# Will this change to a Trainium2 kernel pass its check?

The kernel runs 3 model parts in a row (pe, gru, lumina) on the 8 cores of one Trainium2 chip. It is written with Tile and Bass and kept as a source tree under src/, which a build step joins into one file. The check builds it, runs it in the instruction-level simulator with the race detector on, and compares the outputs with a reference. The source before the change passes.

## The change

~~~diff
--- a/src/common/consts.py
+++ b/src/common/consts.py
@@ -3,7 +3,7 @@
 from src.common.names import ALU, BF, F32, P
 ROWS = (
     ("k_mats", 0, (P, 4, P), BF, "start", "end"),
-    ("k_minus", 1024, (P, P), F32, "start", "end"),
+    ("k_minus", 1024, (P, P), BF, "start", "end"),
     ("k_neghalf", 3200, (P, 1), F32, "start", "end"),
     ("k_eps", 3232, (P, 4), F32, "start", "end"),
 )
@@ -19,7 +19,7 @@
 def load(k, batch):
     nc, sb = k.nc, k.sb
     packed = nc.inline_tensor(tables(), name="const_tables")
-    minus = nc.inline_tensor((-np.eye(P)).astype(np.float32), name="const_minus")
+    minus = nc.inline_tensor((-np.eye(P)).astype(ml_dtypes.bfloat16), name="const_minus")
     batch.load(nc.scalar, sb.k_mats[:, :, :].rearrange("p a b -> p (a b)"), packed[:, :])
     batch.load(nc.scalar, sb.k_minus[:, :], minus[:, :])
     nc.gpsimd.memset(sb.k_neghalf[:, :], -0.5)
--- a/src/common/rope.py
+++ b/src/common/rope.py
@@ -23,25 +23,19 @@
             cols = ps[:, 4 * i * P : (4 * i + angles.shape[1]) * P]
             self.copied = k.act.mark(nc.scalar.copy(out, cols.rearrange("p (t c b) -> p t c b", c=8, b=16)))
 class Turn:
-    cos = sin = done = turned = None
-def rotate(k, raw, raw_mark, n, cos, sin, bank, bank_free, t1, t2, before, outs, adder):
+    turned = sin = done = None
+def rotate(k, raw, raw_mark, n, cos, sin, bank, bank_free, t1, t2, outs):
     nc, sb, r = k.nc, k.sb, Turn()
-    r.adder = adder
     ps = sb.bank(bank)[:, 0:n]
-    for line in (k.pe, k.pool):
-        line.after(*raw_mark)
+    k.pe.after(*raw_mark)
     k.pe.after(*bank_free)
     r.turned = k.pe.mark(nc.tensor.matmul(ps, lhsT=sb.k_turn[:, :], rhs=raw, start=True, stop=True))
-    if before:
-        k.pool.after(before.adder, before.done)
-        k.dve.after(before.adder, before.done)
-    r.cos = k.pool.mark(nc.gpsimd.tensor_mul(t1, raw, cos))
+    k.dve.after(*raw_mark)
+    nc.vector.tensor_mul(t1, raw, cos)
     k.dve.after(k.pe, r.turned)
-    r.sin = k.dve.mark(nc.vector.tensor_mul(t2, ps, sin))
-    adder.after(k.pool, r.cos)
-    adder.after(k.dve, r.sin)
+    r.sin = k.dve.chain(nc.vector.tensor_mul(t2, ps, sin))
     for rows, dst in outs:
-        inst = adder.e.tensor_tensor(out=dst, in0=t1[rows], in1=t2[rows], op=ALU.add)
-        r.done = k.pool.chain(inst) if adder is k.pool else k.dve.mark(inst)
+        inst = nc.vector.tensor_tensor(out=dst, in0=t1[rows], in1=t2[rows], op=ALU.add)
+    r.done = k.dve.mark(inst)
     return r
 
--- a/src/lumina/mod.py
+++ b/src/lumina/mod.py
@@ -22,8 +22,8 @@
     for c in range(KC):
         inst = nc.tensor.matmul(sb.bank(BANK)[:, j : j + 1], lhsT=w[:, c, at * P : (at + 1) * P], rhs=sb.l_silu[:, c : c + 1], start=(c == 0), stop=(c == KC - 1))
     return inst
-def columns(k, silu, first, count):
-    for j in range(first, first + count):
+def columns(k, silu, blocks):
+    for j in blocks:
         inst = chunk(k, j, silu)
     return k.pe.mark(inst)
 def send(k, mark):
--- a/src/lumina/plan.py
+++ b/src/lumina/plan.py
@@ -42,7 +42,7 @@
     ("l_PT", V0 + 35328, (P, 3, 2, 256), BF, "l_att", "l_att"),
     ("l_lnr", V0 + 38400, (P, 2, 256), F32, "l_att", "l_att"),
     ("l_rl", V0 + 40448, (P, 2, 256), F32, "l_att", "l_att"),
-    ("l_m2", V0 + 42496, (P, 6), F32, "l_att", "l_att"),
+    ("l_m2", V0 + 42496, (P, 6), BF, "l_att", "l_att"),
     ("l_mix", V0 + 42528, (P, 2, 256), BF, "l_att", "l_wo"),
     ("l_send", V0 + 43552, (P, 8, 12, 32), BF, "l_wo", "l_down"),
     ("l_x2", V0 + 18432, (P, 12, 32), F32, "l_wo", "l_down"),
--- a/src/lumina/project.py
+++ b/src/lumina/project.py
@@ -58,6 +58,6 @@
         if i == 1:
             v = values(k, 1, h)
         k.dve.after(k.act, tables)
-        turns[i] = rope.rotate(k, sb.l_qg[:, i], (k.dve, normed[i]), TOKENS, sb.l_cosT[:, :], sb.l_sinT[:, :], i, (k.dve, normed[i]), sb.l_t1[:, i], sb.l_t2[:, i], None, plan[i][1], k.dve)
+        turns[i] = rope.rotate(k, sb.l_qg[:, i], (k.dve, normed[i]), TOKENS, sb.l_cosT[:, :], sb.l_sinT[:, :], i, (k.dve, normed[i]), sb.l_t1[:, i], sb.l_t2[:, i], plan[i][1])
     return turns, v
 
--- a/src/pe/attention.py
+++ b/src/pe/attention.py
@@ -60,11 +60,7 @@
         k.x.scatter(f"mix{j}", sb.pe_mixall[:, :, own : own + each], sb.pe_mix[:, :, own : own + each])
 def run(k, p):
     s = State()
-    last = len(CHUNKS) - 1
-    for i in range(len(CHUNKS)):
-        for which in range(2):
-            k.pe.after(p.turns[i, which].adder, p.turns[i, which].done)
-    k.pe.after(k.dve, p.values[last])
+    k.pe.after(k.dve, p.values[len(CHUNKS) - 1])
     k.pe.after(k.pool, p.blank)
     tables.use(k, tables.ATTENTION)
     maxes = [call for job in JOBS for call in max_units(k, s, job)]
--- a/src/pe/first.py
+++ b/src/pe/first.py
@@ -3,7 +3,7 @@
 from src.pe.config import CHUNKS, TILES, columns
 LAST = {3: 0, 7: 1, 9: 2}
 ROTATE = {8: 0, 10: 1, 12: 2}
-ANGLES = {6: 0, 9: 1, 11: 2}
+ANGLES = {5: 0, 7: 1, 8: 2}
 IDLE = {1: 3, 2: 3, 3: 3, 7: 2, 9: 2}
 def blank(k):
     nc, sb = k.nc, k.sb
@@ -41,7 +41,7 @@
             angles.add(k, [(sb.pe_angn[:, a, c[0] : c[0] + c[1]], columns(out, c)) for a, out in enumerate((sb.pe_cosT, sb.pe_sinT))])
         i = ROTATE.get(t)
         if i is not None:
-            project.turn(k, p, i, CHUNKS[i], angles.copied, k.dve if i == 2 else k.pool)
+            project.turn(k, p, i, CHUNKS[i], angles.copied)
             project.values(k, p, i, CHUNKS[i], marks[i][2], bias)
         i = LAST.get(t - 1)
         if i is not None:
--- a/src/pe/layer.py
+++ b/src/pe/layer.py
@@ -29,8 +29,7 @@
     for key, out, in_ in (*load.output_weights(k), *load.up_weights(k), *load.down_weights(k)[:4]):
         k.stream.push(key, out, in_)
     projected = first.run(k, loads)
-    for which in range(2):
-        k.sp.after(projected.turns[2, which].adder, projected.turns[2, which].done)
+    k.sp.after(k.dve, projected.turns[2, 1].done)
     load.own_rows(k, loads.own)
     for key, out, in_ in load.down_weights(k)[4:]:
         k.stream.push(key, out, in_, [(k.dve, k.norms.rows[TILES - 1])])
@@ -47,12 +46,14 @@
     def idle(i):
         if i == 0:
             k.pe.after(k.dve, s.divided[2, 1])
-            k.mod = mod.columns(k, silu, 0, 9)
+            mod.columns(k, silu, (6, 7))
+            warm(k, 6, 4)
         else:
-            warm(k, 6, 8)
-            mod.send(k, k.mod)
+            k.mod = mod.columns(k, silu, (8, 0, 1, 2, 3, 4, 5))
+            warm(k, 6, 4)
     h2 = output.run(k, x_mark, s, idle)
     tables.use(k, tables.GELU)
+    mod.send(k, k.mod)
     act, x2_mark = mlp.up(k, h2)
     tables.use(k, tables.GATES)
     for line in (k.act, k.dve):
--- a/src/pe/plan.py
+++ b/src/pe/plan.py
@@ -27,7 +27,7 @@
     ("pe_PT0", A0, (P, 10, 512), BF, "att", "att"),
     ("pe_PT1", A0 + 10240, (P, 10, 512), BF, "att", "att"),
     ("pe_m2", A0 + 20480, (P, 2, 4, 2), F32, "att", "att"),
-    ("pe_m1", A0 + 20608, (P, 2, 4), F32, "att", "att"),
+    ("pe_m1", A0 + 20608, (P, 2, 4), BF, "att", "att"),
     ("pe_ln", A0 + 20672, (P, 512), F32, "att", "att"),
     ("pe_rl", A0 + 22720, (P, 512), F32, "att", "att"),
     ("pe_mix", A0 + 24768, (P, 8, 160), BF, "att", "wo"),
--- a/src/pe/project.py
+++ b/src/pe/project.py
@@ -53,23 +53,21 @@
     for which, bank in enumerate((BANK_Q, BANK_K)):
         k.act.after(k.pe, marks[which])
         before = s.turns.get((i - 1, which))
-        if before:
-            k.act.after(k.pool, before.cos)
+        k.act.after(k.dve, before.sin if before else None)
         s.raw[i, which] = k.act.mark(
             k.nc.scalar.activation(out=k.sb.pe_qb[:, which, 0:n], in_=k.sb.bank(bank)[:, 0:n], func=ACT.Identity, bias=k.sb.v_cqk[:, which : which + 1], scale=1.0)
         )
-def turn(k, s, i, chunk, tables, adder):
+def turn(k, s, i, chunk, tables):
     sb = k.sb
     _, _, t0, n, _, _ = chunk
     cols = slice(t0, t0 + n)
-    k.pool.after(k.act, tables)
     k.dve.after(k.act, tables)
     for which, dst in enumerate((sb.pe_qa, sb.pe_ka)):
         outs = [(slice(0, 64), dst[0:64, 0, cols]), (slice(64, 128), dst[0:64, 1, cols])]
         before = s.turns.get((i - 1, which))
         s.turns[i, which] = rope.rotate(
             k, sb.pe_qb[:, which, 0:n], (k.act, s.raw[i, which]), n, sb.pe_cosT[:, cols], sb.pe_sinT[:, cols], BANKS_TURN[which],
-            (k.dve, before.sin if before else None), sb.pe_t1[:, which, 0:n], sb.pe_t2[:, which, 0:n], before, outs, adder,
+            (k.dve, before.sin if before else None), sb.pe_t1[:, which, 0:n], sb.pe_t2[:, which, 0:n], outs,
         )
 def values(k, s, i, chunk, mark, bias):
     nc, sb = k.nc, k.sb
~~~

## Review

The diff moves mod.send out of idle to a place after output.run and tables.use, and splits mod.columns into lists of blocks. Starting from these names and BANK in the lumina/mod.py hunk: where are mod.columns, mod.send, k.mod, warm and the BANK constants defined and called across the source?

~~~text
$ grep -rnE 'mod\.(send|columns|chunk|finish|\w+)\(|k\.mod\b|def warm|warm\(|BANKS?(_\w+)? *=|BANKS?(_\w+)?, |sb\.bank\(' src
src/pe/first.py:25:    norm.turn(k, n, 0, (0, 1), project.BANK_SPARE, 10)
src/pe/first.py:34:            norm.turn(k, n, t - 1, (0, 1), project.BANK_SPARE, IDLE.get(t - 1, 0))
src/pe/norm.py:33:    warm(k, spare, idle)
src/pe/output.py:4:BANKS = (0, 1, 2, 3)
src/pe/output.py:5:BANKS_NORM = (4, 5)
src/pe/output.py:34:        ps = sb.bank(BANKS[m % 4])[:, 0:OWN]
src/pe/output.py:48:        sb.k_eps[:, 0:1], BANKS_NORM, sb.pe_h2[:, :, :], lambda i: vectors.col(k, "pe_g_m", i), lambda i: vectors.col(k, "pe_b_m", i), idle,
src/pe/layer.py:41:    silu = mod.condition(k, (k.pool, k.cols))
src/pe/layer.py:43:    warm(k, 5, 12)
src/pe/layer.py:50:            k.mod = mod.columns(k, silu, 0, 9)
src/pe/layer.py:52:            warm(k, 6, 8)
src/pe/layer.py:53:            mod.send(k, k.mod)
src/pe/mlp.py:6:BANKS = (0, 1, 2, 3, 6, 7, 4, 5)
src/pe/mlp.py:7:BANKS_ROWS = (4, 7)
src/pe/mlp.py:14:        ps = sb.bank(BANKS[j % 8])[:, 0:OWN]
src/pe/mlp.py:31:        ps = sb.bank(BANKS[m % 4])[:, 0:OWN]
src/pe/project.py:4:BANK_Q, BANK_K, BANKS_TURN, BANK_V, BANK_SPARE = 2, 3, (4, 5), 6, 7
src/pe/project.py:9:    ps, pv = sb.bank(BANK_Q), sb.bank(BANK_K)[:, 0:P]
src/pe/project.py:38:    for which, bank in enumerate((BANK_Q, BANK_K)):
src/pe/project.py:39:        ps = sb.bank(bank)[:, 0:n]
src/pe/project.py:44:    ps = sb.bank(BANK_V)[:, 0:n]
src/pe/project.py:53:    for which, bank in enumerate((BANK_Q, BANK_K)):
src/pe/project.py:59:            k.nc.scalar.activation(out=k.sb.pe_qb[:, which, 0:n], in_=k.sb.bank(bank)[:, 0:n], func=ACT.Identity, bias=k.sb.v_cqk[:, which : which + 1], scale=1.0)
src/pe/project.py:77:    ps = sb.bank(BANK_V)[:, 0:n].rearrange("p (t f) -> p t f", f=P)
src/pe/attention.py:5:BANKS_MAX, BANKS_SCORE, BANKS_OUT = (0, 2), (4, 5), (6, 7)
src/pe/attention.py:41:    s.weighed[j, h, t] = softmax.value_unit(k, sb.bank(BANKS_OUT[h])[:, 0:n], sb.pe_va[:, t, h * P : h * P + P], probs[:, t, 0:n], s.scored[job, t], t == 0, t == TILES - 1)
src/pe/attention.py:48:    k.act.chain(softmax.log(k, sb.pe_ln[mine, 0:n], sb.bank(BANKS_OUT[h])[sums, 0:n]))
src/pe/attention.py:54:    src = sb.bank(BANKS_OUT[h])[mine, 0:n].rearrange("p (c w) -> p c w", w=each)
src/gru/output.py:6:    ps = sb.bank(bank, 2)[0:n]
src/gru/state.py:3:BANK_A, BANK_B = 5, 6
src/gru/steps.py:5:BANKS_A, BANKS_B, BANK_SPARE = (0, 1), (2, 3), 7
src/gru/steps.py:28:    products(k, sb.g_xT[:, :, s], sb.g_w_in, "r", sb.bank(BANKS_A[s % 2]), True, sb.g_b_in[:, :])
src/gru/steps.py:32:    return products(k, sb.g_xT[:, :, s], sb.g_w_in, "z n", sb.bank(BANKS_B[s % 2]), True, sb.g_b_in[:, :])
src/gru/steps.py:37:    g.copied[s] = k.act.mark(k.nc.scalar.copy(sb.g_xn[:, s % 2], sb.bank(BANKS_B[s % 2])[:, EACH : 2 * EACH]))
src/gru/steps.py:42:    first = products(k, h, sb.g_w_back, "r n", sb.bank(BANKS_A[s % 2]), False)
src/gru/steps.py:44:    return first, products(k, h, sb.g_w_back, "z", sb.bank(BANKS_B[s % 2]), False)
src/gru/steps.py:47:    a, b = sb.bank(BANKS_A[s % 2]), sb.bank(BANKS_B[s % 2])
src/gru/steps.py:89:            warm(k, BANK_SPARE, 9)
src/common/norm.py:7:    ps = k.sb.bank(bank)[:, 0:n]
src/common/norm.py:15:    m = k.act.mark(nc.scalar.activation(out=ln, in_=k.sb.bank(bank)[:, 0:n], func=ACT.Ln, scale=1.0 / width, bias=eps))
(84 lines in all)
~~~

The grep put columns and send calls in pe/layer.py only among the lines shown (40 of 84), and BANKS of pe/mlp.py line 6 runs over banks 0,1,2,3,6,7,4,5. The BANK constant of lumina/mod.py was not among them. Which bank do the modulation columns use, what does send wait for, and what does it copy and mark?

~~~text
$ cat -n src/lumina/mod.py | sed -n '1,60p'
1	from src.common import vectors
2	from src.common.names import ACT, P
3	from src.lumina.config import GAIN_A, GAIN_M, KC
4	BANK = 7
5	def vector(k, which, c=0, count=1):
6	    at = KC * which + c
7	    return k.sb.l_mod[:, :, :].rearrange("p r j -> p (r j)")[:, at : at + count]
8	def condition(k, cols):
9	    nc, sb = k.nc, k.sb
10	    cond = vectors.col(k, "lumina_cond", 0, KC)
11	    k.act.after(*cols)
12	    k.pool.after(*cols)
13	    k.pool.after(k.act, k.act.mark(nc.scalar.activation(out=sb.l_th[:, :], in_=cond, func=ACT.Tanh, scale=0.5)))
14	    k.pool.chain(nc.gpsimd.tensor_mul(sb.l_c0[:, :], sb.l_th[:, :], cond))
15	    k.pool.chain(nc.gpsimd.tensor_add(sb.l_c0[:, :], sb.l_c0[:, :], cond))
16	    return k.pool.mark(nc.gpsimd.tensor_scalar_mul(sb.l_silu[:, :], sb.l_c0[:, :], 0.5))
17	def chunk(k, j, silu):
18	    nc, sb = k.nc, k.sb
19	    w, key, at = (sb.l_w_mod0, "l_mod1", j) if j < 6 else (sb.l_w_mod1, "l_mod0", j - 6) if j < 8 else (sb.l_w_mod2, "l_mod2", 0)
20	    k.pe.after(k.pool, silu)
21	    k.stream.wait(k.pe, key)
22	    for c in range(KC):
23	        inst = nc.tensor.matmul(sb.bank(BANK)[:, j : j + 1], lhsT=w[:, c, at * P : (at + 1) * P], rhs=sb.l_silu[:, c : c + 1], start=(c == 0), stop=(c == KC - 1))
24	    return inst
25	def columns(k, silu, first, count):
26	    for j in range(first, first + count):
27	        inst = chunk(k, j, silu)
28	    return k.pe.mark(inst)
29	def send(k, mark):
30	    nc, sb = k.nc, k.sb
31	    k.dve.after(k.pe, mark)
32	    k.pool.after(k.dve, k.dve.mark(nc.vector.tensor_add(sb.l_modown[:, :], sb.bank(BANK)[:, 0:9], vectors.col(k, "lumina_b_mod", 0, 9))))
33	    k.x.gather("mod", sb.l_mod[:, :, :], sb.l_modown[:, :])
34	def gains(k):
35	    nc, sb = k.nc, k.sb
36	    k.x.arrived(k.dve, "mod")
37	    nc.vector.tensor_scalar_add(sb.l_g1[:, :], vector(k, GAIN_A, 0, KC), 1.0)
38	    return k.dve.mark(nc.vector.tensor_scalar_add(sb.l_g2[:, :], vector(k, GAIN_M, 0, KC), 1.0))
~~~

lumina/mod.py puts the nine columns in bank 7 (line 4); send (lines 29-33) lets DVE read bank 7 after a PE mark, and gather follows on Pool. Column 6 and 7 wait for key l_mod0, 8 for l_mod2, 0 to 5 for l_mod1. Following the layer.py hunk: in which order do idle, send, warm, mlp.up and the stream pushes stand?

~~~text
$ cat -n src/pe/layer.py | sed -n '1,75p'
1	from src.common import consts, tables, vectors
2	from src.common.lines import Batch
3	from src.common.warm import warm
4	from src.gru import layer as gru_layer
5	from src.lumina import layer as lumina_layer
6	from src.lumina import load as lumina_load
7	from src.lumina import mod
8	from src.pe import attention, first, load, mlp, output, project
9	from src.pe.config import TILES
10	class Loads:
11	    def __init__(self, k):
12	        tc = k.tc
13	        self.early, self.late, self.consts, self.qkv = (Batch(tc, n) for n in ("early", "late", "consts", "qkv"))
14	        self.angles, self.own = Batch(tc, "angles"), Batch(tc, "own")
15	        self.x = [Batch(tc, f"x{t}") for t in range(TILES)]
16	def start(k):
17	    loads = Loads(k)
18	    load.x_tiles(k, loads.x)
19	    consts.load(k, loads.consts)
20	    load.projection_weights(k, loads.qkv)
21	    vectors.load_early(k, loads.early)
22	    load.angles(k, loads.angles)
23	    vectors.load_late(k, loads.late)
24	    return loads
25	def run(k):
26	    nc, sb = k.nc, k.sb
27	    loads = start(k)
28	    loads.x[TILES - 1].done(k.sp)
29	    for key, out, in_ in (*load.output_weights(k), *load.up_weights(k), *load.down_weights(k)[:4]):
30	        k.stream.push(key, out, in_)
31	    projected = first.run(k, loads)
32	    for which in range(2):
33	        k.sp.after(projected.turns[2, which].adder, projected.turns[2, which].done)
34	    load.own_rows(k, loads.own)
35	    for key, out, in_ in load.down_weights(k)[4:]:
36	        k.stream.push(key, out, in_, [(k.dve, k.norms.rows[TILES - 1])])
37	    for key, out, in_ in lumina_load.mod_weights(k)[:1]:
38	        k.stream.push(key, out, in_, [(k.pe, projected.last)])
39	    k.pe.after(k.act, projected.angles)
40	    k.cols = vectors.turn(k, loads.late, project.BANK_SPARE)
41	    silu = mod.condition(k, (k.pool, k.cols))
42	    s = attention.run(k, projected)
43	    warm(k, 5, 12)
44	    x_mark = output.own_transposed(k, loads.own, (2, 3), (s.max_ring.read[s.max_ring.count - 1],) * 2)
45	    for key, out, in_ in lumina_load.mod_weights(k)[1:]:
46	        k.stream.push(key, out, in_, [(k.dve, x_mark)])
47	    def idle(i):
48	        if i == 0:
49	            k.pe.after(k.dve, s.divided[2, 1])
50	            k.mod = mod.columns(k, silu, 0, 9)
51	        else:
52	            warm(k, 6, 8)
53	            mod.send(k, k.mod)
54	    h2 = output.run(k, x_mark, s, idle)
55	    tables.use(k, tables.GELU)
56	    act, x2_mark = mlp.up(k, h2)
57	    tables.use(k, tables.GATES)
58	    for line in (k.act, k.dve):
59	        k.x.departed(line, k.x.sent)
60	    gru_layer.prefetch(k)
61	    lumina_layer.prefetch_early(k)
62	    entry = gru_layer.Entry(k, gru_layer.small_loads(k, [(k.pe, k.wo_done)]))
63	    return mlp.down(k, act, x2_mark, entry.chunk), entry
~~~

The same results named BANKS of pe/mlp.py line 6, which includes bank 7, the bank of the modulation columns (lumina/mod.py line 4). Following that bank number: which of the blocks in up take bank 7, and what does the PE wait for before writing it, now that send stands immediately before mlp.up in the diff?

~~~text
$ cat -n src/pe/mlp.py | sed -n '1,60p'
1	from src.common import vectors
2	from src.common.names import ACT, ALU, P
3	from src.pe.config import HIDDEN, KC, OWN
4	from src.pe.plan import DN_HEAD
5	HC = HIDDEN // P
6	BANKS = (0, 1, 2, 3, 6, 7, 4, 5)
7	BANKS_ROWS = (4, 7)
8	def up(k, ready):
9	    nc, sb = k.nc, k.sb
10	    act = {}
11	    for line, mark in ready:
12	        k.pe.after(line, mark)
13	    for j in range(HC):
14	        ps = sb.bank(BANKS[j % 8])[:, 0:OWN]
15	        if j % 4 == 0:
16	            k.stream.wait(k.pe, f"w_up{j // 4}")
17	        k.pe.after(k.act, act.get(j - 8))
18	        for c in range(KC):
19	            inst = nc.tensor.matmul(ps, lhsT=sb.w_up[:, j // 4, c, (j % 4) * P : (j % 4 + 1) * P], rhs=sb.pe_h2[:, c], start=(c == 0), stop=(c == KC - 1))
20	        k.act.after(k.pe, k.pe.mark(inst))
21	        act[j] = k.act.mark(nc.scalar.activation(out=sb.pe_hid[:, j], in_=ps, func=ACT.Gelu_apprx_tanh, bias=vectors.col(k, "pe_b_up", j), scale=1.0))
22	        if j % 4 == 3:
23	            k.up_done[j // 4] = k.pe.n
24	    bias = sb.v_bdls[:, :].unsqueeze(2).broadcast_to([P, KC, OWN])
25	    k.dve.after(*ready[0])
26	    return act, k.dve.mark(nc.vector.tensor_tensor(out=sb.pe_x2[:, :, :], in0=sb.pe_x2[:, :, :], in1=bias, op=ALU.add))
27	def down(k, act, x2_mark, follow):
28	    nc, sb = k.nc, k.sb
29	    y = {}
30	    for m in range(KC):
31	        ps = sb.bank(BANKS[m % 4])[:, 0:OWN]
32	        k.pe.after(k.act, act[24 + m % 4])
33	        k.pe.after(k.dve, y.get(m - 4))
34	        for j in range(HC):
35	            if m == 0:
36	                k.pe.after(k.act, act[j])
37	                if j % 4 == 0:
38	                    k.stream.wait(k.pe, f"w_dn{j // 4}")
39	            w = sb.w_dn[:, j] if j < DN_HEAD else sb.w_dn_tail[:, j - DN_HEAD]
40	            inst = nc.tensor.matmul(ps, lhsT=w[:, m * P : (m + 1) * P], rhs=sb.pe_hid[:, j], start=(j == 0), stop=(j == HC - 1))
41	        k.dve.after(k.pe, k.pe.mark(inst))
42	        k.dve.after(k.dve, x2_mark)
43	        y[m] = k.dve.mark(
44	            nc.vector.scalar_tensor_tensor(out=sb.pe_y0[:, m], in0=ps, scalar=vectors.col(k, "pe_ls_m", m), in1=sb.pe_x2[:, m], op0=ALU.mult, op1=ALU.add)
45	        )
46	        follow(m, y[m])
47	    k.down_done = k.pe.n
48	    return y
49	def rows(k, y):
50	    nc, sb = k.nc, k.sb
51	    a, b = sb.bank_bf(BANKS_ROWS[0]), sb.bank_bf(BANKS_ROWS[1])[0:32]
52	    for m in range(KC):
53	        k.pe.after(k.dve, y[m])
54	        nc.tensor.transpose(a[:, m * P : (m + 1) * P], sb.pe_y0[:, m, 0:P], sb.k_ident[:, :])
55	        inst = nc.tensor.transpose(b[:, m * P : (m + 1) * P], sb.pe_y0[:, m, P:OWN], sb.k_ident[:, :])
56	    turned = k.pe.mark(inst)
57	    k.act.after(k.pe, turned)
58	    k.dve.after(k.pe, turned)
59	    wide = k.act.mark(nc.scalar.copy(sb.pe_y0n[:, 0], a))
60	    return wide, k.dve.mark(nc.vector.tensor_copy(sb.pe_y0n[0:32, 1], b))
~~~

mlp.up writes bank 7 first at j equal to 5 (line 14), with waits on ready, on w_up keys and on act.get(j - 8), which is empty below 8. In layer.py send now stands after output.run. Following h2, the ready list: which marks does output.run return, and where does idle run within it?

~~~text
$ cat -n src/pe/output.py | sed -n '1,60p'
1	from src.common import norm, vectors
2	from src.common.names import ALU, P
3	from src.pe.config import EPS, KC, OWN, WIDTH
4	BANKS = (0, 1, 2, 3)
5	BANKS_NORM = (4, 5)
6	def own_transposed(k, batch, banks, free):
7	    nc, sb = k.nc, k.sb
8	    batch.done(k.pe)
9	    for half in range(2):
10	        ps = sb.bank_bf(banks[half])[:, 0 : 4 * OWN].rearrange("p (k t) -> p k t", k=4)
11	        k.pe.after(*free[half])
12	        for i in range(4):
13	            c = 4 * half + i
14	            nc.tensor.transpose(ps[:, i, 0:P], sb.pe_xo[:, 0, c * P : (c + 1) * P], sb.k_ident[:, :])
15	            inst = nc.tensor.transpose(ps[:, i, P:OWN], sb.pe_xo[0:32, 1, c * P : (c + 1) * P], sb.k_ident[0:32, 0:32])
16	        k.dve.after(k.pe, k.pe.mark(inst))
17	        mark = k.dve.mark(nc.vector.tensor_copy(sb.pe_xT[:, 4 * half : 4 * half + 4], ps))
18	    return mark
19	def run(k, x_mark, attention, idle):
20	    nc, sb = k.nc, k.sb
21	    bias = sb.v_bols[:, :].unsqueeze(2).broadcast_to([P, KC, OWN])
22	    k.dve.after(k.dve, x_mark)
23	    k.dve.after(k.pool, k.cols)
24	    for h in range(2):
25	        k.dve.after(k.pe, attention.weighed[2, h, 9])
26	    added = k.dve.mark(nc.vector.tensor_tensor(out=sb.pe_x2[:, :, :], in0=sb.pe_xT[:, :, :], in1=bias, op=ALU.add))
27	    for j in range(3):
28	        k.x.arrived(k.pe, f"mix{j}")
29	    for i in range(2):
30	        k.stream.wait(k.pe, f"w_o{i}")
31	    k.pe.after(k.dve, x_mark)
32	    read, parts = {}, []
33	    for m in range(KC):
34	        ps = sb.bank(BANKS[m % 4])[:, 0:OWN]
35	        k.pe.after(k.dve, read.get(m - 4))
36	        for r in range(KC):
37	            inst = nc.tensor.matmul(ps, lhsT=sb.w_o[:, r, m * P : (m + 1) * P], rhs=sb.pe_mixall[:, r], start=(r == 0), stop=(r == KC - 1))
38	        k.dve.after(k.pe, k.pe.mark(inst))
39	        k.dve.after(k.dve, added)
40	        read[m] = k.dve.mark(
41	            nc.vector.scalar_tensor_tensor(out=sb.pe_x2[:, m], in0=ps, scalar=vectors.col(k, "pe_ls_a", m), in1=sb.pe_x2[:, m], op0=ALU.mult, op1=ALU.add)
42	        )
43	        k.act.after(k.dve, read[m])
44	        parts.append((sb.pe_x2b[:, m], k.act, k.act.mark(nc.scalar.copy(sb.pe_x2b[:, m], sb.pe_x2[:, m]))))
45	    k.wo_done = k.pe.n
46	    return norm.feature_norm(
47	        k, sb.pe_x2[:, :, :], read[KC - 1], parts, sb.pe_c[:, :, :], sb.pe_sq[:, :, :], sb.pe_rstd[:, 1], sb.pe_rstd[:, 0], KC, OWN, WIDTH,
48	        sb.k_eps[:, 0:1], BANKS_NORM, sb.pe_h2[:, :, :], lambda i: vectors.col(k, "pe_g_m", i), lambda i: vectors.col(k, "pe_b_m", i), idle,
49	    )
~~~

The grep named common/norm.py lines 7 and 15, and pe/output.py line 48 passes idle and BANKS_NORM on to a norm. Following that argument: when are idle(0) and idle(1) called, which engines write the normalized tile, and which marks come back for mlp.up to wait on?

~~~text
$ cat -n src/common/norm.py | sed -n '1,60p'
1	from src.common.names import ACT, ALU, P
2	def affine(k, line, out, x, scale, shift):
3	    if line is k.act:
4	        return line.mark(k.nc.scalar.activation(out=out, in_=x, func=ACT.Identity, scale=scale, bias=shift))
5	    return line.mark(k.nc.vector.tensor_scalar(out=out, in0=x, scalar1=scale, scalar2=shift, op0=ALU.mult, op1=ALU.add))
6	def sums(k, parts, bank, n):
7	    ps = k.sb.bank(bank)[:, 0:n]
8	    for i, (part, line, mark) in enumerate(parts):
9	        k.pe.after(line, mark)
10	        inst = k.nc.tensor.matmul(ps, lhsT=k.sb.k_ones[:, :], rhs=part, start=(i == 0), stop=(i == len(parts) - 1))
11	    return k.pe.mark(inst)
12	def root(k, bank, n, mark, width, eps, ln, rstd):
13	    nc = k.nc
14	    k.act.after(k.pe, mark)
15	    m = k.act.mark(nc.scalar.activation(out=ln, in_=k.sb.bank(bank)[:, 0:n], func=ACT.Ln, scale=1.0 / width, bias=eps))
16	    k.act.after(k.act, m)
17	    m = k.act.mark(nc.scalar.activation(out=rstd, in_=ln, func=ACT.Exp, scale=-0.5))
18	    return m
19	def feature_norm(k, x, x_mark, parts, c, sq, ln, rstd, chunks, n, width, eps, banks, out, gain, bias, idle=None):
20	    nc, sb = k.nc, k.sb
21	    total = sums(k, parts, banks[0], n)
22	    mean = sb.bank(banks[0])[:, 0:n].unsqueeze(1).broadcast_to([P, chunks, n])
23	    k.dve.after(k.pe, total)
24	    k.dve.after(k.dve, x_mark)
25	    centred = k.dve.mark(nc.vector.scalar_tensor_tensor(out=c, in0=mean, scalar=-1.0 / width, in1=x, op0=ALU.mult, op1=ALU.add))
26	    if idle:
27	        idle(0)
28	    k.act.after(k.dve, centred)
29	    half = chunks // 2
30	    squares = []
31	    for a, b in ((0, half), (half, chunks)):
32	        m = k.act.mark(nc.scalar.activation(out=sq[:, a:b], in_=c[:, a:b], func=ACT.Square))
33	        squares += [(sq[:, i], k.act, m) for i in range(a, b)]
34	    total = sums(k, squares, banks[1], n)
35	    if idle:
36	        idle(1)
37	    m = root(k, banks[1], n, total, width, eps, ln, rstd)
38	    k.dve.after(k.act, m)
39	    k.dve.after(k.dve, centred)
40	    m = k.dve.chain(nc.vector.tensor_mul(c, c, rstd.unsqueeze(1).broadcast_to([P, chunks, n])))
41	    k.act.after(k.dve, m)
42	    marks = [(line, affine(k, line, out[:, i], c[:, i], gain(i), bias(i))) for i, line in ((i, (k.dve, k.act)[i % 2]) for i in range(chunks))]
43	    return marks[-2:]
~~~

norm.feature_norm returns the marks of its last two affine operations, DVE and ACT (lines 42-43), so with send after output.run the bank 7 read stands behind the DVE mark in ready. Hazards: bank 7 overwritten in up, DVE chain order in rope, BF tiles, stream key order. Where are mark, after, chain, bank, and the stream methods defined?

~~~text
$ grep -rnE 'class |def (mark|after|chain|bank|bank_bf|wait|push|use|gather|arrived|departed|warm|done|scatter)\(' src/common
src/common/warm.py:1:def warm(k, bank, count):
src/common/arena.py:16:class Arena:
src/common/arena.py:31:    def bank(self, first, count=1):
src/common/arena.py:33:    def bank_bf(self, first, count=1):
src/common/lines.py:1:class Line:
src/common/lines.py:7:    def mark(self, inst):
src/common/lines.py:11:    def chain(self, inst):
src/common/lines.py:15:    def after(self, line, value):
src/common/lines.py:19:class Batch:
src/common/lines.py:26:    def done(self, line):
src/common/stream.py:2:class Stream:
src/common/stream.py:8:    def push(self, key, out, in_, free=()):
src/common/stream.py:17:    def wait(self, line, key):
src/common/tables.py:5:def use(k, name):
src/common/results.py:2:class Rows:
src/common/results.py:11:    def arrived(self, k, line):
src/common/rope.py:2:class Tables:
src/common/rope.py:25:class Turn:
src/common/exchange.py:1:class Exchange:
src/common/exchange.py:14:    def gather(self, key, dst, src, behind=None):
src/common/exchange.py:16:    def scatter(self, key, dst, src, behind=None):
src/common/exchange.py:18:    def arrived(self, line, key):
src/common/exchange.py:23:    def departed(self, line, sent):
src/common/softmax.py:2:class Pass:
~~~

The grep put Line in common/lines.py lines 1-18 with Batch behind it, Arena.bank in arena.py line 31 and Stream.wait in stream.py line 17. What does mark count, does after add only an explicit wait, and what does chain make the engine wait for?

~~~text
$ cat -n src/common/lines.py | sed -n '1,35p'
1	class Line:
2	    def __init__(self, tc, engine, name):
3	        self.e, self.name = engine, name
4	        self.sem = tc.alloc_semaphore(f"line_{name}")
5	        self.n = 0
6	        self.seen = {}
7	    def mark(self, inst):
8	        inst.then_inc(self.sem, 1)
9	        self.n += 1
10	        return self.n
11	    def chain(self, inst):
12	        value = self.mark(inst)
13	        self.after(self, value)
14	        return value
15	    def after(self, line, value):
16	        if value and self.seen.get(line.name, 0) < value:
17	            self.e.wait_ge(line.sem, value)
18	            self.seen[line.name] = value
19	class Batch:
20	    def __init__(self, tc, name):
21	        self.name, self.sem, self.n = name, tc.alloc_semaphore(f"batch_{name}"), 0
22	    def load(self, engine, out, in_):
23	        engine.dma_start(out=out, in_=in_).then_inc(self.sem, 16)
24	        self.n += 16
25	        return self
26	    def done(self, line):
27	        if line.seen.get(self.name, 0) < self.n:
28	            line.e.wait_ge(self.sem, self.n)
29	            line.seen[self.name] = self.n
~~~

The same grep put bank and bank_bf at common/arena.py lines 31 and 33. The bank 7 hazard also depends on whether Tile itself adds a wait between these two accesses. Is bank a view of one plain PSUM allocation?

~~~text
$ cat -n src/common/arena.py | sed -n '1,45p'
1	from src.common.names import BF, F32, P
2	FIRST, END = 16512, 229344
3	BANK = 512
4	STAGES = ("start", "qkv", "att", "wo", "up", "down", "gru", "gru_out", "l_in", "l_qkv", "l_att", "l_wo", "l_ff", "l_down", "end")
5	WIDTH = {BF: 2, F32: 4}
6	def row_bytes(shape, dtype):
7	    n = WIDTH[dtype]
8	    for d in shape[1:]:
9	        n *= d
10	    return n
11	def clash(a, b):
12	    (_, at_a, shape_a, type_a, from_a, to_a), (_, at_b, shape_b, type_b, from_b, to_b) = a, b
13	    bytes_meet = at_a < at_b + row_bytes(shape_b, type_b) and at_b < at_a + row_bytes(shape_a, type_a)
14	    stage = STAGES.index
15	    return bytes_meet and stage(from_a) <= stage(to_b) and stage(from_b) <= stage(to_a)
16	class Arena:
17	    def __init__(self, nc, rows):
18	        self.rows = list(rows)
19	        for i, a in enumerate(self.rows):
20	            assert a[1] % 32 == 0 and FIRST + a[1] + row_bytes(a[2], a[3]) <= END, a
21	            for b in self.rows[:i]:
22	                assert not clash(a, b), (a, b)
23	        self._whole = {}
24	        for name, at, shape, dtype, _, _ in self.rows:
25	            self._whole[name] = nc.alloc_sbuf_tensor_at(name, list(shape), dtype, offset=FIRST + at)
26	            setattr(self, name, self._whole[name])
27	        self._psum = nc.alloc_psum_tensor("psum_banks", [P, 8 * BANK], F32)
28	    def whole(self, names):
29	        shapes = {name: shape for name, _, shape, _, _, _ in self.rows}
30	        return [*(self._whole[n][tuple(slice(None) for _ in shapes[n])] for n in names), self._psum[:, :]]
31	    def bank(self, first, count=1):
32	        return self._psum[:, first * BANK : (first + count) * BANK]
33	    def bank_bf(self, first, count=1):
34	        return self.bank(first, count).bitcast(BF)
~~~

The same grep put Stream.push and Stream.wait at common/stream.py lines 8 and 17. The new order of columns takes 6, 7, 8 and then 0 to 5, so PE waits for l_mod0, l_mod2, l_mod1. Does wait count one shared queue, or a count per key, and can a late key hold up an earlier one?

~~~text
$ cat -n src/common/stream.py | sed -n '1,30p'
1	LANES = 6
2	class Stream:
3	    def __init__(self, tc, sp):
4	        self.sp = sp
5	        self.sems = [tc.alloc_semaphore(f"stream_{i}") for i in range(LANES)]
6	        self.count = 0
7	        self.at = {}
8	    def push(self, key, out, in_, free=()):
9	        i, lane = self.count, self.count % LANES
10	        if i >= LANES:
11	            self.sp.e.wait_ge(self.sems[lane], 16 * (i // LANES))
12	        for line, mark in free:
13	            self.sp.after(line, mark)
14	        self.sp.e.dma_start(out=out, in_=in_).then_inc(self.sems[lane], 16)
15	        self.at[key] = i
16	        self.count += 1
17	    def wait(self, line, key):
18	        i = self.at[key]
19	        lane, value = i % LANES, 16 * (i // LANES + 1)
20	        name = f"stream_{lane}"
21	        if line.seen.get(name, 0) < value:
22	            line.e.wait_ge(self.sems[lane], value)
23	            line.seen[name] = value
~~~

Line.after adds only explicit waits, chain waits on its own mark, PSUM is one tensor here (arena.py line 27), and stream waits count per lane. Still open: who else uses Turn.cos or adder, and who uses the tiles turned BF and k_minus?

~~~text
$ grep -rnE 'k_minus|pe_m1|l_m2\b|\.adder|\.cos\b|rotate\(|def use|load_table|^ +self\.(sp|pool|e|k|tc)\b|\.e\.(wait|dma)|def gather|self\._?send\(' src
src/main.py:13:        self.tc, self.nc, self.ins, self.outs = tc, tc.nc, ins, outs
src/main.py:17:        self.pool, self.sp = Line(tc, nc.gpsimd, "pool"), Line(tc, nc.sync, "sp")
src/pe/layer.py:33:        k.sp.after(projected.turns[2, which].adder, projected.turns[2, which].done)
src/pe/project.py:57:            k.act.after(k.pool, before.cos)
src/pe/project.py:70:        s.turns[i, which] = rope.rotate(
src/pe/plan.py:30:    ("pe_m1", A0 + 20608, (P, 2, 4), F32, "att", "att"),
src/pe/attention.py:22:        m = sb.pe_m1[:, h, 0:tiles]
src/pe/attention.py:66:            k.pe.after(p.turns[i, which].adder, p.turns[i, which].done)
src/gru/layer.py:18:        self.k, self.g, self.small, self.spread = k, steps.Steps(), small, None
src/common/lines.py:3:        self.e, self.name = engine, name
src/common/lines.py:17:            self.e.wait_ge(line.sem, value)
src/common/lines.py:28:            line.e.wait_ge(self.sem, self.n)
src/common/stream.py:4:        self.sp = sp
src/common/stream.py:11:            self.sp.e.wait_ge(self.sems[lane], 16 * (i // LANES))
src/common/stream.py:13:            self.sp.after(line, mark)
src/common/stream.py:14:        self.sp.e.dma_start(out=out, in_=in_).then_inc(self.sems[lane], 16)
src/common/stream.py:22:            line.e.wait_ge(self.sems[lane], value)
src/common/tables.py:5:def use(k, name):
src/common/consts.py:6:    ("k_minus", 1024, (P, P), F32, "start", "end"),
src/common/consts.py:24:    batch.load(nc.scalar, sb.k_minus[:, :], minus[:, :])
src/common/rope.py:27:def rotate(k, raw, raw_mark, n, cos, sin, bank, bank_free, t1, t2, before, outs, adder):
src/common/rope.py:29:    r.adder = adder
src/common/rope.py:36:        k.pool.after(before.adder, before.done)
src/common/rope.py:37:        k.dve.after(before.adder, before.done)
src/common/rope.py:38:    r.cos = k.pool.mark(nc.gpsimd.tensor_mul(t1, raw, cos))
src/common/rope.py:41:    adder.after(k.pool, r.cos)
src/common/exchange.py:3:        self.tc, self.nc = tc, nc
src/common/exchange.py:14:    def gather(self, key, dst, src, behind=None):
src/common/exchange.py:15:        return self.send(key, dst, src, behind, repeat="R p f -> S p R f")
src/common/exchange.py:17:        return self.send(key, dst, src, behind, rearrange="R p S f -> S p R f")
src/common/exchange.py:21:            line.e.wait_ge(sem, value)
src/common/exchange.py:25:            line.e.wait_ge(self.left, sent)
src/common/softmax.py:27:        inst = nc.tensor.matmul(ps[:, i * P : (i + 1) * P], lhsT=m[:, i : i + 1], rhs=k.sb.k_minus[:, :], start=True, stop=True)
src/lumina/layer.py:13:        self.k, self.batch, self.angles = k, enter.load_angles(k), None
src/lumina/layer.py:16:        self.k.pe.after(self.k.act, self.angles)
src/lumina/project.py:61:        turns[i] = rope.rotate(k, sb.l_qg[:, i], (k.dve, normed[i]), TOKENS, sb.l_cosT[:, :], sb.l_sinT[:, :], i, (k.dve, normed[i]), sb.l_t1[:, i], sb.l_t2[:, i], None, plan[i][1], k.dve)
src/lumina/plan.py:45:    ("l_m2", V0 + 42496, (P, 6), F32, "l_att", "l_att"),
src/lumina/plan.py:61:    "k_mats", "k_eps", "k_minus", "v_cols", "pe_y0", "g_w_o", "g_hC", "g_b_o", "g_y1", "l_mod", "l_g1", "l_g2", "l_nall", "l_hT", "l_cosT", "l_sinT",
src/lumina/plan.py:62:    "l_sq", "l_rs", "l_ln", "l_qg", "l_t1", "l_t2", "l_qa", "l_ka", "l_va", "l_PT", "l_lnr", "l_rl", "l_m2", "l_mix", "l_send", "l_recv", "l_w_qkv",
src/lumina/attention.py:15:        maxima[h] = k.dve.mark(nc.vector.reduce_max(out=sb.l_m2[:, 2 * h : 2 * h + 2], in_=ps.rearrange("p (t n) -> p t n", t=TILES), axis=AXIS.X))
(41 lines in all)
~~~

The grep (40 of 41 lines) showed pe_m1 at attention.py line 22 and k_minus at softmax.py line 27, and reads of Turn.cos and adder in files the diff rewrites; tables.use has its def but no body shown. For the bank 7 hazard: does gather, through send in common/exchange.py, add any wait for PE?

~~~text
$ cat -n src/common/exchange.py | sed -n '1,40p'
1	class Exchange:
2	    def __init__(self, tc, nc):
3	        self.tc, self.nc = tc, nc
4	        self.left, self.sent = tc.alloc_semaphore("exchange_left"), 0
5	        self.came = {}
6	    def send(self, key, dst, src, behind=None, **pattern):
7	        if behind:
8	            self.arrived(*behind)
9	        sem = self.tc.alloc_semaphore(f"came_{key}")
10	        self.nc.gpsimd.remote_dma_broadcast_einops(dst, src, sem, self.left, **pattern)
11	        self.sent += self.nc.gpsimd.remote_dma_broadcast_local_sem_inc
12	        self.came[key] = (sem, 16)
13	        return self.sent
14	    def gather(self, key, dst, src, behind=None):
15	        return self.send(key, dst, src, behind, repeat="R p f -> S p R f")
16	    def scatter(self, key, dst, src, behind=None):
17	        return self.send(key, dst, src, behind, rearrange="R p S f -> S p R f")
18	    def arrived(self, line, key):
19	        sem, value = self.came[key]
20	        if line.seen.get(key, 0) < value:
21	            line.e.wait_ge(sem, value)
22	            line.seen[key] = value
23	    def departed(self, line, sent):
24	        if line.seen.get("left", 0) < sent:
25	            line.e.wait_ge(self.left, sent)
26	            line.seen["left"] = sent
~~~

The last lines showed no wait for PE in gather: send starts a broadcast on gpsimd and waits only for a given behind. So the mark that DVE makes on reading bank 7 is waited for by Pool, and the lines of mlp.up that were read show no PE wait for it. The body of tables.use was not read. Does the check report the bank 7 overlap?

## Verdict

1. The change moves mod.send from idle(1) to after output.run and tables.use, immediately before mlp.up. It also moves the Pool work of rope.rotate to DVE, makes k_minus, pe_m1 and l_m2 BF, and reorders the columns.
2. Bank 7: mod.py line 4 and line 32 make DVE read bank 7, columns 0 to 8. mlp.py line 6 gives bank 7 to j = 5, whose matmul writes columns from 0 (line 14).
3. Before: idle(1) ran at norm.py line 36, ahead of the DVE affine marks of line 42. PE waited for ready (marks[-2:], DVE and ACT), so the DVE mark in ready covered the earlier read.
4. Now: the read is issued behind those marks. At j = 5 PE has ready, the w_up keys and act.get(-3), which is empty. Line.after adds only explicit waits; bank is a slice of one PSUM tensor (arena.py 27-32). The mark of the read goes to Pool, and exchange.py 6-13 adds no PE wait. Nothing read orders the matmul behind the DVE read: a write after read on bank 7.
5. Stream order: each key waits for its own lane count and all mod pushes precede idle, so l_mod0 first does not block in the lines read.
6. Rope: chain waits for r.sin on DVE before the additions; whether DVE order covers the unmarked t1 product is open. BF rounding in softmax and the body of tables.use are open too, and weigh less than bank 7.

Forecast: data race.

## The check

~~~text
tile_stack_pe_gru_lumina.py: 44 modules, 1693 lines
E   concourse.bass_interp.WorkerRaceCondition: Worker process crashed during simulation: 1 (exit code 1), 2 (exit code 1), 3 (exit code 1), 4 (exit code 1), 5 (exit code 1), 6 (exit code 1), 7 (exit code 1), 8 (exit code 1)
E   Worker 1 raised bass_rust.PsumBankConflict: PSUM bank conflict (core 0): PE WRITE(psum_banks) and the earlier DVE READ(psum_banks) both use PSUM bank 7, partitions 0-31, and nothing orders them: the earlier instruction is DVE instruction #150 and engine PE is only synchronized with DVE instructions through #149. Two engines may not access one 2048-byte PSUM bank within the same 32-partition quadrant at the same time, reads included and whether or not their bytes overlap (here partitions 0-127 on DVE and 0-127 on PE): the bank is one single-ported RAM per partition and the hardware does not arbitrate. On trn2 the NEFF runs to completion and NRT reports TRAINIUM_NC_ERROR_TYPE_PSUM_COLLISION (NRT_EXEC_COMPLETED_WITH_ERR, code 1004), a colliding read can return corrupted data and a colliding Activation or DVE write is mostly dropped; measured for every pairing of a PE write, an Activation read or write and a DVE read or write in one block, clean across quadrants and across banks. Order the two with a semaphore wait, or put them on different banks. (neuron-cc's scheduler fences such p
E   Prior Instruction I-1791 : DVE TensorTensor wait:S[line_pe]>=211 out=[dt.float32@timed_kernel/l_modown_181_set:[[9, 128], [1, 9]]] in=[dt.float32@psum_banks_set+3584:[[4096, 128], [1, 9]], dt.float32@timed_kernel/v_cols_106_set+80:[[128, 128], [1, 9]]] op=AluOpType.add  update:S[line_dve]++1 layer=timed_kernel
E   Current Instruction I-1847 :  PE Matmult out=[dt.float32@psum_banks_set+3584:[[4096, 128], [1, 160]]] in=[dt.bfloat16@timed_kernel/pe_h2_150_set:[[1280, 128], [1, 160]], dt.bfloat16@timed_kernel/w_up_118_set+4224:[[32768, 128], [1, 128]]] start_tensor_calc=True stop_tensor_calc=False tile_size=(128, 128) tile_position=(0, 0)  layer=timed_kernel
E   Prior READ AP: PhysicalAccessPattern(ap=[[4096, 128], [1, 9]], offset=3584, dtype=dt.float32, dynamic_ap_info=None, memref='psum_banks', memsetref='psum_banks_set', shape_register=None, bass_ap=None)
E   Current WRITE AP: PhysicalAccessPattern(ap=[[4096, 128], [1, 160]], offset=3584, dtype=dt.float32, dynamic_ap_info=None, memref='psum_banks', memsetref='psum_banks_set', shape_register=None, bass_ap=None)
E   Prior Instruction Traceback:
E     File "test_sim_stack_pe_gru_lumina.py", line 1161, in test_tile_stack_pe_gru_lumina
E       _rtest()
E     File "test_sim_stack_pe_gru_lumina.py", line 867, in test_tile_stack_pe_gru_lumina
E       _ret = tile_stack_pe_gru_lumina_kernel(tc, ins, outs)
E     File "src/main.py:35, in tile_stack_pe_gru_lumina_kernel
E       schedule__run(k)
E     File "src/schedule.py:12, in schedule__run
E       y, entry = pe_layer__run(k)
E     File "src/pe/layer.py:56, in pe_layer__run
E       lumina_mod__send(k, k.mod)
E     File "src/lumina/mod.py:32, in lumina_mod__send
E       k.pool.after(k.dve, k.dve.mark(nc.vector.tensor_add(sb.l_modown[:, :], sb.bank(lumina_mod__BANK)[:, 0:9], common_vectors__col(k, "lumina_b_mod", 0, 9))))
E   Current Instruction Traceback:
E     File "test_sim_stack_pe_gru_lumina.py", line 1161, in test_tile_stack_pe_gru_lumina
E       _rtest()
E     File "test_sim_stack_pe_gru_lumina.py", line 867, in test_tile_stack_pe_gru_lumina
E       _ret = tile_stack_pe_gru_lumina_kernel(tc, ins, outs)
E     File "src/main.py:35, in tile_stack_pe_gru_lumina_kernel
E       schedule__run(k)
E     File "src/schedule.py:12, in schedule__run
E       y, entry = pe_layer__run(k)
E     File "src/pe/layer.py:57, in pe_layer__run
E       act, x2_mark = pe_mlp__up(k, h2)
E     File "src/pe/mlp.py:19, in pe_mlp__up
E       inst = nc.tensor.matmul(ps, lhsT=sb.w_up[:, j // 4, c, (j % 4) * common_names__P : (j % 4 + 1) * common_names__P], rhs=sb.pe_h2[:, c], start=(c == 0), stop=(c == pe_config__KC - 1))
E   (The other workers' errors are in this exception's `raised`, and on stderr.)
1 failed
~~~

## Finding the cause

The check reports the bank 7 overlap: DVE instruction 150, the read of mod.py line 32, against the matmul of mlp.py line 19, with PE synchronized through DVE 149. Following the traceback into layer.py lines 56 and 57: how do idle, send and mlp.up stand in the changed file, and which lines stand between send and up?

~~~text
$ cat -n src/pe/layer.py | sed -n '38,64p'
38	    k.pe.after(k.act, projected.angles)
39	    k.cols = vectors.turn(k, loads.late, project.BANK_SPARE)
40	    silu = mod.condition(k, (k.pool, k.cols))
41	    s = attention.run(k, projected)
42	    warm(k, 5, 12)
43	    x_mark = output.own_transposed(k, loads.own, (2, 3), (s.max_ring.read[s.max_ring.count - 1],) * 2)
44	    for key, out, in_ in lumina_load.mod_weights(k)[1:]:
45	        k.stream.push(key, out, in_, [(k.dve, x_mark)])
46	    def idle(i):
47	        if i == 0:
48	            k.pe.after(k.dve, s.divided[2, 1])
49	            mod.columns(k, silu, (6, 7))
50	            warm(k, 6, 4)
51	        else:
52	            k.mod = mod.columns(k, silu, (8, 0, 1, 2, 3, 4, 5))
53	            warm(k, 6, 4)
54	    h2 = output.run(k, x_mark, s, idle)
55	    tables.use(k, tables.GELU)
56	    mod.send(k, k.mod)
57	    act, x2_mark = mlp.up(k, h2)
58	    tables.use(k, tables.GATES)
59	    for line in (k.act, k.dve):
60	        k.x.departed(line, k.x.sent)
61	    gru_layer.prefetch(k)
62	    lumina_layer.prefetch_early(k)
63	    entry = gru_layer.Entry(k, gru_layer.small_loads(k, [(k.pe, k.wo_done)]))
64	    return mlp.down(k, act, x2_mark, entry.chunk), entry
~~~

The lines show send at 56 and up at 57 with nothing between them, and the columns split over idle at lines 49 and 52. The mark of the read reaches Pool only through mod.py line 32. If send hands that mark back and up waits for it where a block takes bank 7, does the check pass?

The message names PSUM bank 7: DVE TensorTensor, instruction 150, reads it at src/lumina/mod.py line 32, and the PE matmul of src/pe/mlp.py line 19 writes it while PE is synchronized with DVE through 149. The move of mod.send in src/pe/layer.py from idle(1) to line 56 set this off. In idle(1) the read was issued ahead of the DVE affine marks of src/common/norm.py line 42, so the ready list that up waits for covered it. At line 56 it is issued behind those marks. The block j = 5 of up takes bank 7 from BANKS, act.get(j - 8) is empty there, and the DVE mark of the read is handed to Pool, not to PE.

~~~diff
--- a/src/lumina/mod.py
+++ b/src/lumina/mod.py
@@ -29,8 +29,10 @@
 def send(k, mark):
     nc, sb = k.nc, k.sb
     k.dve.after(k.pe, mark)
-    k.pool.after(k.dve, k.dve.mark(nc.vector.tensor_add(sb.l_modown[:, :], sb.bank(BANK)[:, 0:9], vectors.col(k, "lumina_b_mod", 0, 9))))
+    read = k.dve.mark(nc.vector.tensor_add(sb.l_modown[:, :], sb.bank(BANK)[:, 0:9], vectors.col(k, "lumina_b_mod", 0, 9)))
+    k.pool.after(k.dve, read)
     k.x.gather("mod", sb.l_mod[:, :, :], sb.l_modown[:, :])
+    return read
 def gains(k):
     nc, sb = k.nc, k.sb
     k.x.arrived(k.dve, "mod")
--- a/src/pe/layer.py
+++ b/src/pe/layer.py
@@ -53,8 +53,8 @@
             warm(k, 6, 4)
     h2 = output.run(k, x_mark, s, idle)
     tables.use(k, tables.GELU)
-    mod.send(k, k.mod)
-    act, x2_mark = mlp.up(k, h2)
+    held = {mod.BANK: mod.send(k, k.mod)}
+    act, x2_mark = mlp.up(k, h2, held)
     tables.use(k, tables.GATES)
     for line in (k.act, k.dve):
         k.x.departed(line, k.x.sent)
--- a/src/pe/mlp.py
+++ b/src/pe/mlp.py
@@ -5,7 +5,7 @@
 HC = HIDDEN // P
 BANKS = (0, 1, 2, 3, 6, 7, 4, 5)
 BANKS_ROWS = (4, 7)
-def up(k, ready):
+def up(k, ready, held):
     nc, sb = k.nc, k.sb
     act = {}
     for line, mark in ready:
@@ -15,6 +15,7 @@
         if j % 4 == 0:
             k.stream.wait(k.pe, f"w_up{j // 4}")
         k.pe.after(k.act, act.get(j - 8))
+        k.pe.after(k.dve, held.get(BANKS[j % 8]))
         for c in range(KC):
             inst = nc.tensor.matmul(ps, lhsT=sb.w_up[:, j // 4, c, (j % 4) * P : (j % 4 + 1) * P], rhs=sb.pe_h2[:, c], start=(c == 0), stop=(c == KC - 1))
         k.act.after(k.pe, k.pe.mark(inst))
~~~

PE waits at j = 5 for the DVE mark of the bank 7 read, so the reported conflict should be gone, with send still after output.run. The read itself waits only for the earlier column mark, so no cycle is expected. The check likely passes; rope order on DVE and the BF maxima remain unproven.

~~~text
tile_stack_pe_gru_lumina.py: 44 modules, 1696 lines
Relative error of output 0 in the simulator: 2.944e-03
Relative error of output 1 in the simulator: 3.911e-03
Relative error of output 2 in the simulator: 4.379e-03
1 passed
~~~

The fix was run again with one part left out at a time (lines of the changed kernel):
- src/lumina/mod.py:32: needed; without it: E   NameError: name 'read' is not defined
- src/lumina/mod.py:34: needed; without it: E   concourse.bass_interp.WorkerRaceCondition: Worker process crashed during simulation: 1 (exit code 1), 2 (exit code 1), 3 (exit code 1), 4 (exit code 1), 5 (exit code 1), 6 (exit code 1), 7 (exit c
- src/pe/layer.py:56: needed; without it: E   TypeError: pe_mlp__up() missing 1 required positional argument: 'held'
- src/pe/mlp.py:8: needed; without it: E   TypeError: pe_mlp__up() takes 2 positional arguments but 3 were given
- src/pe/mlp.py:18: needed; without it: E   concourse.bass_interp.WorkerRaceCondition: Worker process crashed during simulation: 1 (exit code 1), 2 (exit code 1), 3 (exit code 1), 4 (exit code 1), 5 (exit code 1), 6 (exit code 1), 7 (exit c

## Why

The change moved mod.send in src/pe/layer.py from idle(1) to the line before mlp.up. Its tensor_add in src/lumina/mod.py reads PSUM bank 7 on DVE, and block j = 5 of src/pe/mlp.py writes bank 7 on PE. The ready list carries a DVE mark from src/common/norm.py line 42; the read came before that mark and now comes after it. The failing run names the read as DVE instruction 150, with PE synchronized through 149. Handing the mark of the read to PE at that block made the check pass; without the return or the wait a WorkerRaceCondition came back.

In these versions the bank 7 write held where PE had waited for the DVE mark of the read or a later one, and failed where it had waited only for an earlier one.

Read before the verdict: src/lumina/mod.py:1-60, src/pe/layer.py:1-75, src/pe/mlp.py:1-60, src/pe/output.py:1-60, src/common/norm.py:1-60, src/common/lines.py:1-35, src/common/arena.py:1-45, src/common/stream.py:1-30, src/common/exchange.py:1-40.
